# Will this change to a Trainium2 kernel pass its check?

The kernel runs 4 model parts in a row (aimv2, gmlpb, mamba370, rnnt) on the 8 cores of one Trainium2 chip. It is written with Tile and Bass and kept as a source tree under src/, which a build step joins into one file. The check builds it, runs it in the instruction-level simulator with the race detector on, and compares the outputs with a reference. The source before the change passes.

## The change

~~~diff
--- a/src/aimv2/dense.py
+++ b/src/aimv2/dense.py
@@ -1,4 +1,4 @@
-from src.aimv2.down import down_first
+from src.aimv2.down import first_out, first_sums
 from src.aimv2.gate_up import gate_up
 from src.aimv2.project import norm, project
 from src.common.dims import ACT, GELU, LN_EXP, SILU
@@ -35,7 +35,8 @@
         nc.scalar.preload_act_table_set(LN_EXP)
         copied[0].hold(nc.tensor, copied[1])
         k.dve.hold(nc.tensor, ready)
-        *_, ready = down_first(k, 0, k.bank[4])
+        first_sums(k, 0, k.bank[4])
+        ready = first_out(k, 0, k.bank[4])
         turn.tiles([k.bank[b] for b in (5, 7, 3, 6)])
         warm(k, k.bank[0], 4)
         ready = dense_in.norm_in(k, ready, [k.bank[4]])
--- a/src/aimv2/down.py
+++ b/src/aimv2/down.py
@@ -1,33 +1,29 @@
 from src.common.dims import ABC, ALU, D
 from src.common.section import finished
-def down_first(k, n, bank, between=1):
-    nc, pe, dve = k.nc, k.pe, k.dve
-    for f in range(22):
+TILES = 22
+def first_sums(k, n, bank, lo=0, hi=TILES, last_use=False):
+    nc = k.nc
+    for f in range(lo, hi):
         k.stream.ready(nc.tensor, f"down{n}{f // 8}")
-        last = nc.tensor.matmul(bank[0:ABC, :], k["hid"][:, f, 0:ABC], k[f"down{n}{f // 8}"][:, f % 8, :], start=f == 0, stop=f == 21)
-        if f == 21:
-            c = pe(last)
-            for j in range(3):
-                k.stream.release(f"down{n}{j}", pe, c, last=False)
-            pe.hold(nc.vector, c)
-            cols = slice(512 * n, 512 * n + 512)
-            c = dve(nc.vector.tensor_tensor(k["y0_0"][:, cols], bank[0:ABC, :], k["x1_0"][:, cols], ALU.add))
-            finished(k, "y0_0", (dve, c))
-        if f % between == between - 1:
-            yield c if f == 21 else None
-def down_rest(k, bank):
-    nc, pe, dve = k.nc, k.pe, k.dve
-    for f in range(22):
+        last = nc.tensor.matmul(bank[0:ABC, :], k["hid"][:, f, 0:ABC], k[f"down{n}{f // 8}"][:, f % 8, :], start=f == 0, stop=f == TILES - 1)
+    return k.pe(last)
+def first_out(k, n, bank):
+    k.pe.hold(k.nc.vector)
+    cols = slice(512 * n, 512 * n + 512)
+    c = k.dve(k.nc.vector.tensor_tensor(k["y0_0"][:, cols], bank[0:ABC, :], k["x1_0"][:, cols], ALU.add))
+    finished(k, "y0_0", (k.dve, c))
+    return c
+def rest_sums(k, bank):
+    nc = k.nc
+    for f in range(TILES):
         for n in range(2):
             k.stream.ready(nc.tensor, f"down{n}{f // 8}")
-            last = nc.tensor.matmul(bank[D * n:D * n + D, :], k["hid"][:, f, ABC:ABC + D], k[f"down{n}{f // 8}"][:, f % 8, :], start=f == 0, stop=f == 21)
-        if f == 21:
-            c = pe(last)
-            for n in range(2):
-                for j in range(3):
-                    k.stream.release(f"down{n}{j}", pe, c)
-            pe.hold(nc.vector, c)
-            finished(k, "y0_1", (dve, dve(nc.vector.tensor_tensor(k["y0_1"][:], bank[:], k["x1_1"][:], ALU.add))))
-        if f % 2:
-            yield
+            last = nc.tensor.matmul(bank[D * n:D * n + D, :], k["hid"][:, f, ABC:ABC + D], k[f"down{n}{f // 8}"][:, f % 8, :], start=f == 0, stop=f == TILES - 1)
+    c = k.pe(last)
+    for n in range(2):
+        for j in range(3):
+            k.stream.release(f"down{n}{j}", k.pe, c)
+def rest_out(k, bank):
+    k.pe.hold(k.nc.vector)
+    finished(k, "y0_1", (k.dve, k.dve(k.nc.vector.tensor_tensor(k["y0_1"][:], bank[:], k["x1_1"][:], ALU.add))))
 
--- a/src/gmlpb/dense_out.py
+++ b/src/gmlpb/dense_out.py
@@ -1,4 +1,4 @@
-from src.aimv2.down import down_first
+from src.aimv2.down import first_sums
 from src.common.dims import ABC, ALU
 from src.common.feed import warm
 from src.common.section import finished, section
@@ -28,6 +28,5 @@
         warm(k, k.bank[4], 8)
         finished(k, "send4", (dve, norm_in(k, c, k.bank[6])))
         tap_diagonals(k)
-        for _ in down_first(k, 1, k.bank[4], 22):
-            pass
+        first_sums(k, 1, k.bank[7], 10)
 
--- a/src/gmlpb/spatial.py
+++ b/src/gmlpb/spatial.py
@@ -1,5 +1,5 @@
+from src.aimv2.down import first_sums
 from src.common.dims import ABC
-from src.common.feed import warm
 from src.common.section import behind, finished, section
 from src.gmlpb.config import TILE
 def spatial(k):
@@ -26,5 +26,5 @@
         for b in range(4):
             finished(k, f"bank{b}", (pe, pe.n), copied[b])
         behind(k)
-        warm(k, k.bank[4], 10)
+        first_sums(k, 1, k.bank[7], 0, 10)
 
--- a/src/mamba370/mix.py
+++ b/src/mamba370/mix.py
@@ -8,6 +8,7 @@
         k, nc = self.k, self.k.nc
         bank = self.banks[h % 2]
         k.act.hold(nc.tensor, self.exp[h - 2][1] if h > 1 else self.rows)
+        k.dve.hold(nc.tensor, self.columns)
         c = k.pe(nc.tensor.matmul(bank[:], k["heads"][:, h:h + 1].to_broadcast([12, 128]), k["run3"][:], start=True, stop=True))
         self.scaled[h] = (bank, c)
     def fade(self, h):
--- a/src/mamba370/project.py
+++ b/src/mamba370/project.py
@@ -5,7 +5,7 @@
     nc, recv, hT = k.nc, k["recv4"], k["mhT"]
     k.pool(nc.gpsimd.memset(k["pre"][:, :, 0:4], 0.0))
     ready = []
-    for t, (engine, lane) in enumerate(((nc.vector, k.dve), (nc.scalar, k.act), (nc.vector, k.dve), (nc.gpsimd, k.pool))):
+    for t, (engine, lane) in enumerate(((nc.vector, k.dve), (nc.scalar, k.act), (nc.vector, k.dve), (nc.scalar, k.act))):
         copy = engine.copy if engine is nc.scalar else engine.tensor_copy
         ready.append((lane, lane(copy(hT[:, t, 0:480].rearrange("p (i c j) -> p i c j", i=STEPS, c=CORES), recv[:, :, t, 0:A].rearrange("p c (i j) -> p i c j", i=STEPS)))))
     ready.append((k.dve, k.dve(nc.vector.tensor_copy(hT[:, :, 480:512].rearrange("p k (c j) -> p k c j", c=CORES), recv[:, :, :, A:AB].rearrange("p c k j -> p k c j")))))
--- a/src/mamba370/sequence.py
+++ b/src/mamba370/sequence.py
@@ -1,10 +1,11 @@
-from src.aimv2.down import down_rest
-from src.common.feed import Feed, warm
+from src.aimv2.down import first_out, rest_sums
+from src.common.feed import warm
 from src.common.section import behind, finished, section
 from src.mamba370 import link
 from src.mamba370.mix import Mix
 from src.mamba370.project import Project, in_order
 from src.mamba370.steps import running_sum, softplus, step_sizes
+from src.rnnt.loads import biases
 EXP = "exp_and_others"
 def sequence(k):
     nc = k.nc
@@ -12,15 +13,19 @@
         p = Project(k, k.bank[1:3], k.bank[3:5])
         for lane, c in in_order(k):
             lane.hold(nc.tensor, c)
-        ready = step_sizes(k, k.bank[7])
+        ready = step_sizes(k, k.bank[6])
         k.pe.hold(nc.sync)
-        k.stream.issue("mwo10")
+        k.stream.issue("rback0")
         nc.scalar.preload_act_table_set(EXP)
         p.tile(2, nc.vector, k.dve)
         ready = softplus(k, ready)
+        k.dve.hold(nc.sync, first_out(k, 1, k.bank[7]))
+        rows = biases(k, k.io[0])
+        k.stream.issue("mwo10")
         p.tile(3, nc.scalar, k.act)
         p.tile(0, nc.vector, k.dve)
-        mix = Mix(k, k.bank[5:7], running_sum(k, ready, k.bank[7], k.bank[0]))
+        mix = Mix(k, [k.bank[5], k.bank[6]], running_sum(k, ready, k.bank[6], k.bank[0]))
+        k.pool.hold(nc.tensor)
         p.conv(2)
         p.tile(1, nc.scalar, k.act)
         mix.spread(0)
@@ -54,7 +59,8 @@
         mix.join(3)
         mix.product(3, vd)
         end = mix.finish(1, nc.vector, k.dve)
+        finished(k, ["rrow", "bo", "bmd"], (k.io[0], rows))
         finished(k, "send5", (k.dve, end), (k.pool, first))
         behind(k)
-        Feed(down_rest(k, k.bank[0])).drain()
+        rest_sums(k, k.bank[0])
 
--- a/src/rnnt/last.py
+++ b/src/rnnt/last.py
@@ -1,29 +1,27 @@
+from src.aimv2.down import rest_out
 from src.common.dims import LN_EXP, SIGMOID
 from src.common.feed import Feed, warm
 from src.common.section import behind, finished, section
 from src.mamba370 import own
 from src.rnnt.drive import drive
-from src.rnnt.loads import biases
 from src.rnnt.loop import loop
 from src.rnnt.mlp import mlp, residual, statistics
 def last(k):
     nc = k.nc
     with section(k, "last"):
-        rows = biases(k, k.io[2])
         padded = k.pool(nc.gpsimd.memset(k["trC"][:], 0.0))
         nc.scalar.preload_act_table_set(LN_EXP)
         gained, squared = own.gains_out(k)
+        rest_out(k, k.bank[0])
         k.dve.hold(nc.sync, gained[0])
         k.stream.issue("mwo11")
-        first = Feed(own.w_out(k, 0, gained, lambda: k.act.hold(nc.vector, scale), k.bank[0]))
+        first = Feed(own.w_out(k, 0, gained, lambda: k.act.hold(nc.vector, scale), k.bank[2]))
         first.take(4)
         scale = own.sums(k, squared, k.bank[1])
         nc.scalar.preload_act_table_set(SIGMOID)
         first.drain()
         ready = k.dve.n
-        k.io[2].hold(nc.tensor, rows)
         ready = drive(k, ready)
-        k.io[2].hold(nc.vector, rows)
         k.pool.hold(nc.vector, padded)
         k.stream.issue("rup0")
         k.stream.issue("rdn0")
--- a/src/rnnt/plan.py
+++ b/src/rnnt/plan.py
@@ -2,7 +2,7 @@
 from src.common.dims import A, BF16, F32, STEPS
 from src.rnnt.config import DIM, GATES
 PLAN = {
-    "rrow": (W + 16896, [1, GATES], BF16),
+    "rrow": (W, [1, GATES], BF16),
     "rxT": (W + 41760, [128, 4, A], BF16),
     "drive": (W + 42272, [A, 3, DIM], BF16),
     "trT": (W + 45344, [128, STEPS + 1, 128], BF16),
@@ -11,8 +11,8 @@
     "hb": (W + 49184, [128, 128], BF16),
     **{n: (W + 49440 + 512 * i, [128, 128], F32) for i, n in enumerate(("rg", "zg", "ng", "rn", "rn2", "zh", "omz", "nt"))},
     "trC": (W + 53536, [128, 4, 64], BF16),
-    "bo": (W + 19968, [128, 128], BF16),
-    "bmd": (W + 20224, [128, 128], BF16),
+    "bo": (W + 3072, [128, 128], BF16),
+    "bmd": (W + 3328, [128, 128], BF16),
     "x3": (W + 54048, [128, 2, 128], F32),
     "rhn": (W + 55072, [128, 2, 128], BF16),
     "rhT": (W + 55584, [128, 4, 64], BF16),
~~~

## Review

The change moves the first ten down1 sums to spatial and all of them to another bank, moves the biases load earlier to other offsets, and moves one Mamba copy from gpsimd to scalar. Which files does src/ hold, so that placement and section code can be found?

~~~text
$ wc -l src/*
    1 src/NAME
   68 src/aimv2/attend.py
   94 src/aimv2/attention.py
   12 src/aimv2/config.py
   65 src/aimv2/dense.py
   32 src/aimv2/down.py
   42 src/aimv2/gate_up.py
   30 src/aimv2/loads.py
   54 src/aimv2/norm.py
   45 src/aimv2/plan.py
   56 src/aimv2/project.py
   38 src/aimv2/qkv.py
   38 src/aimv2/scores.py
  206 src/build.py
   19 src/common/arena.py
   48 src/common/consts.py
   10 src/common/dims.py
    8 src/common/exchange.py
   23 src/common/feed.py
   15 src/common/flips.py
   36 src/common/kit.py
   29 src/common/lanes.py
   17 src/common/norms.py
   28 src/common/outputs.py
   27 src/common/section.py
   44 src/common/stream.py
   44 src/common/vectors.py
    2 src/gmlpb/config.py
   76 src/gmlpb/dense_in.py
   32 src/gmlpb/dense_out.py
   34 src/gmlpb/loads.py
   23 src/gmlpb/plan.py
   29 src/gmlpb/position.py
   29 src/gmlpb/spatial.py
   26 src/main.py
    3 src/mamba370/config.py
   33 src/mamba370/link.py
   12 src/mamba370/loads.py
   57 src/mamba370/mix.py
   45 src/mamba370/own.py
   39 src/mamba370/plan.py
   49 src/mamba370/project.py
   59 src/mamba370/sequence.py
   47 src/mamba370/steps.py
   23 src/mamba370/weights.py
    2 src/rnnt/config.py
   23 src/rnnt/drive.py
   45 src/rnnt/last.py
   24 src/rnnt/loads.py
   69 src/rnnt/loop.py
  100 src/rnnt/mlp.py
   23 src/rnnt/plan.py
   47 src/schedule.py
 2080 total
~~~

The listing gave the files, with src/mamba370/sequence.py at 59 lines as the centre of the change. In what order does the old sequence section issue its work, and which banks does each step use?

~~~text
$ cat -n src/mamba370/sequence.py | sed -n '1,59p'
1	from src.aimv2.down import down_rest
2	from src.common.feed import Feed, warm
3	from src.common.section import behind, finished, section
4	from src.mamba370 import link
5	from src.mamba370.mix import Mix
6	from src.mamba370.project import Project, in_order
7	from src.mamba370.steps import running_sum, softplus, step_sizes
8	EXP = "exp_and_others"
9	def sequence(k):
10	    nc = k.nc
11	    with section(k, "mamba_sequence"):
12	        p = Project(k, k.bank[1:3], k.bank[3:5])
13	        for lane, c in in_order(k):
14	            lane.hold(nc.tensor, c)
15	        ready = step_sizes(k, k.bank[7])
16	        k.pe.hold(nc.sync)
17	        k.stream.issue("mwo10")
18	        nc.scalar.preload_act_table_set(EXP)
19	        p.tile(2, nc.vector, k.dve)
20	        ready = softplus(k, ready)
21	        p.tile(3, nc.scalar, k.act)
22	        p.tile(0, nc.vector, k.dve)
23	        mix = Mix(k, k.bank[5:7], running_sum(k, ready, k.bank[7], k.bank[0]))
24	        p.conv(2)
25	        p.tile(1, nc.scalar, k.act)
26	        mix.spread(0)
27	        p.conv(3)
28	        mix.fade(0)
29	        mix.spread(1)
30	        p.conv(0)
31	        got, copied = link.links(k, [(k.dve, p.u[3]), (k.act, mix.rows), *p.evac.values()], [k.bank[1], k.bank[2], k.bank[0]])
32	        p.conv(1)
33	        k.dve.hold(nc.tensor, mix.columns)
34	        p.gate(0, k.bank[7])
35	        mix.spread(2)
36	        mix.fade(1)
37	        mix.join(0)
38	        k.dve.hold(nc.tensor, got)
39	        k.act.hold(nc.tensor, copied)
40	        vd = link.values(k, p.u[1], k.bank[1])
41	        mix.acc = k.bank[3:5]
42	        mix.product(0, vd)
43	        mix.fade(2)
44	        mix.spread(3)
45	        mix.join(1)
46	        mix.product(1, vd)
47	        mix.fade(3)
48	        p.gate(1, k.bank[2])
49	        k.stream.release("wf", k.pe, k.pe.n)
50	        mix.join(2)
51	        first = mix.finish(0, nc.gpsimd, k.pool)
52	        mix.product(2, vd)
53	        warm(k, k.bank[0], 4)
54	        mix.join(3)
55	        mix.product(3, vd)
56	        end = mix.finish(1, nc.vector, k.dve)
57	        finished(k, "send5", (k.dve, end), (k.pool, first))
58	        behind(k)
59	        Feed(down_rest(k, k.bank[0])).drain()
~~~

The listing named src/schedule.py with 47 lines. In what order does it run the sections and the sends?

~~~text
$ cat -n src/schedule.py | sed -n '1,47p'
1	from src.aimv2 import loads as aimv2_loads
2	from src.aimv2.attention import attention
3	from src.aimv2.dense import dense
4	from src.common import exchange, outputs, vectors
5	from src.common.dims import AB, ABC
6	from src.common.section import section
7	from src.gmlpb import loads as gmlpb_loads
8	from src.gmlpb.dense_out import dense_out
9	from src.gmlpb.spatial import spatial
10	from src.mamba370 import loads as mamba_loads
11	from src.mamba370.sequence import sequence
12	from src.rnnt.last import last
13	from src.rnnt import loads as rnnt_loads
14	LOADS = [*gmlpb_loads.POSITION, *aimv2_loads.FIRST, *mamba_loads.W_IN, *aimv2_loads.DOWN[0], *gmlpb_loads.W_IN, *gmlpb_loads.W_OUT,
15	         *aimv2_loads.DOWN[1], *mamba_loads.W_OUT[0], *rnnt_loads.GATES, *mamba_loads.W_OUT[1], *rnnt_loads.DENSE]
16	SLOT = [*range(14), 1,
17	        0, 2, 3,
18	        4, 5, 6,
19	        7, 8, 9, 10, 11,
20	        12, 13, 1,
21	        0, 2,
22	        7, 8, 9, 10,
23	        11, 3,
24	        7, 8, 0, 2, 11]
25	def run(k):
26	    outs = k.outs
27	    attention(k)
28	    turn = "R e S t -> S e R t"
29	    exchange.send(k, (k["recv1a"][:], k["send1a"][:], turn), (k["recv1b"][:], k["send1b"][:], turn))
30	    with section(k, "vectors"):
31	        vectors.turn(k, k.bank[4:6])
32	    dense(k)
33	    exchange.send(k, (k["recv2"][:], k["gvn"][:].rearrange("p (s f) -> p s f", s=8), "R t S f -> S t R f"))
34	    spatial(k)
35	    exchange.send(k, (k["recv3"][:], k["send3"][:], "R f S q t -> S f R q t"))
36	    dense_out(k)
37	    exchange.send(k, (k["recv4"][:], k["send4"][:], "R p q l -> S p R q l"))
38	    sequence(k)
39	    exchange.send(k, (k["recv5"][:], k["send5"][:], "R p S f l -> S p R f l"))
40	    y1, first, rest = outputs.gather(k, ("y1_all", k["y1"][:]), ("y0_first", k["y0_0"][:]), ("y0_rest", k["y0_1"][:]))
41	    last(k)
42	    outputs.store(k, outs[1], y1, ABC)
43	    y2, = outputs.gather(k, ("y2_all", k["y2"][:]))
44	    outputs.store(k, outs[0], first, ABC)
45	    outputs.store_last(k, outs[0], rest)
46	    outputs.store(k, outs[2], y2, AB)
47	    outputs.store_halves(k, outs[3], outputs.gather_halves(k, k["y3"]))
~~~

Line 40 of src/schedule.py gathers y0_1 before last(k) at line 41, where the change now writes it. What does outputs.gather read, and when?

~~~text
$ cat -n src/common/outputs.py | sed -n '1,28p'
1	from src.common import exchange
2	from src.common.dims import A, AB, ABC, BF16, CORES, D, SEQ
3	def on_first(k):
4	    return k.tc.If(k.core == 0)
5	def gather(k, *sources):
6	    out = [k.nc.dram_tensor(name, [CORES, *t.shape], BF16) for name, t in sources]
7	    exchange.send(k, *[(g[:], t, "R p f -> S R p f") for g, (_, t) in zip(out, sources)])
8	    return out
9	def store(k, out, g, rows):
10	    start = k.nc.sync.dma_start
11	    with on_first(k):
12	        start(out=out[0:480, :].rearrange("(i c j) f -> c i (j f)", c=CORES, j=SEQ), in_=g[:, 0:A, :].rearrange("c (i j) f -> c i (j f)", j=SEQ))
13	        start(out=out[480:512, :].rearrange("(c r) f -> c r f", c=8), in_=g[:, A:AB, :])
14	        if rows == ABC:
15	            start(out=out[512:768, :].rearrange("(c r) f -> c r f", c=8), in_=g[:, AB:ABC, :])
16	def gather_halves(k, y3):
17	    out = [k.nc.dram_tensor(f"y3_{h}", [CORES, 32, 512], BF16) for h in range(2)]
18	    exchange.send(k, *[(g[:], y3[:, h, :], "R (j t) f -> S R t (j f);j=4") for h, g in enumerate(out)])
19	    return out
20	def store_halves(k, out, halves):
21	    with on_first(k):
22	        for h, g in enumerate(halves):
23	            rows = out[240 * h:240 * h + 240, :].rearrange("(i c j) f -> c i (j f)", c=CORES, j=SEQ)
24	            k.nc.sync.dma_start(out=rows, in_=g[:, 0:30, :].rearrange("c (i j) f -> c i (j f)", j=SEQ))
25	def store_last(k, out, g):
26	    with on_first(k):
27	        for n in range(2):
28	            k.nc.sync.dma_start(out=out[768:1280, 512 * n:512 * n + 512].rearrange("(c r) f -> c r f", c=8), in_=g[:, D * n:D * n + D, :])
~~~

The hazards to look at are y0_1 gathered before it is written, rrow, bo and bmd over a live tile, and bank7 shared with another user. Where do x1, hid, y0_0 and y0_1 lie in the aimv2 plan?

~~~text
$ cat -n src/aimv2/plan.py | sed -n '1,45p'
1	from src.aimv2.config import DIM, T, TILES
2	from src.common.arena import CONST, EXTRA, RECV
3	from src.common.arena import WORK as W
4	from src.common.dims import ABC, BF16, D, F32, OWN
5	XN, PT = 4, 8
6	PLAN = {
7	    "hT": (W, [128, 8, T], BF16),
8	    "wqkv": (W + 20480, [128, 8, 3, 128], BF16),
9	    "qT": (W + 26624, [128, T], BF16),
10	    "kT": (W + 29184, [128, T], BF16),
11	    "v": (W + 31744, [128, 10, 132], BF16),
12	    "garows": (W + 34400, [8, 128], BF16),
13	    "ga": (W + 34400 + 256, [128, 8], F32),
14	    "stats1": (W + 34688, [128, 2, 16], F32),
15	    "junk": (W + 34816, [128, DIM], BF16),
16	    **{f"xn{i}": (W + 36864 + 2048 * i, [128, DIM], BF16) for i in range(XN)},
17	    **{f"xt{i}": (W + 45056 + 2048 * i, [128, DIM], BF16) for i in range(TILES)},
18	    **{f"pT{i}": (W + 38912 + 1024 * i, [128, 512], BF16) for i in range(PT)},
19	    "diag": (W + 47104, [128, 4, 128], BF16),
20	    "nmb0": (W + 48128, [128, 512], BF16),
21	    "nmb1": (W + 49152, [128, 512], BF16),
22	    "mixn": (W + 50176, [128, 4, 128], BF16),
23	    "send1a": (RECV + 14848, [128, 8, ABC], BF16),
24	    "send1b": (EXTRA + 6144, [128, 8, D], BF16),
25	    "mx": (CONST + 5216, [128, 10, 4], F32),
26	    "nm": (CONST + 5376, [128, 10], F32),
27	    "rinv": (CONST + 5440, [128, 12], F32),
28	    "recv1a": (RECV, [128, 8, ABC], BF16),
29	    "recv1b": (RECV + 1536, [128, 8, D], BF16),
30	    "x1_0": (W, [ABC, DIM], F32),
31	    "x1_1": (W + 4096, [128, 512], F32),
32	    "h2_0": (W + 6144, [ABC, DIM], BF16),
33	    "h2_1": (W + 8192, [128, 512], BF16),
34	    "h2T": (W + 9216, [128, 8, OWN], BF16),
35	    "y0_0": (W + 12352, [ABC, DIM], BF16),
36	    "y0_1": (W + 14400, [128, 512], BF16),
37	    "stats2": (W + 15424, [128, 16], F32),
38	    "hid": (W + 32768, [128, 22, OWN], BF16),
39	    "sg0": (W + 39808, [128, 3, OWN], BF16),
40	    "sg1": (W + 40768, [128, 3, OWN], BF16),
41	    "xo_0": (W + 59136, [ABC, DIM], BF16),
42	    "xo_1": (W + 61184, [128, 512], BF16),
43	    "gm_0": (W + 62208, [ABC, DIM], BF16),
44	    "gm_1": (W + 64256, [128, 512], BF16),
45	}
~~~

The change leaves sums in bank7 from spatial through dense_out to the sequence section. Which banks does the present dense_out use, and what does it wait for?

~~~text
$ cat -n src/gmlpb/dense_out.py | sed -n '1,32p'
1	from src.aimv2.down import down_first
2	from src.common.dims import ABC, ALU
3	from src.common.feed import warm
4	from src.common.section import finished, section
5	from src.mamba370.own import norm_in
6	from src.mamba370.weights import tap_diagonals
7	def dense_out(k):
8	    nc, pe, dve = k.nc, k.pe, k.dve
9	    with section(k, "gmlpb_out"):
10	        side, prod, y = k["recv3"][:].rearrange("p c q t -> p (c q) t"), k["prod"], k["y1"]
11	        for h in range(2):
12	            tiles = slice(8 * h, 8 * h + 8)
13	            c = dve(nc.vector.tensor_tensor(prod[:, tiles], side[:, tiles], k["uT"][:, tiles], ALU.mult))
14	            dve.hold(nc.tensor, c)
15	            if h == 0:
16	                dve.hold(nc.sync, c)
17	                k.stream.issue("mwo00")
18	            k.stream.ready(nc.tensor, f"wout{h}")
19	            for u in range(8 * h, 8 * h + 8):
20	                last = nc.tensor.matmul(k.bank[5][0:ABC, :], prod[:, u, :], k[f"wout{h}"][:, u % 8, :], start=u == 0, stop=False)
21	        row = slice(96, 97)
22	        c = pe(nc.tensor.matmul(k.bank[5][0:ABC, :], k["ones"][row, 0:ABC], k["brow"][row, 0:512], start=False, stop=True))
23	        for h in range(2):
24	            k.stream.release(f"wout{h}", pe, c)
25	        pe.hold(nc.vector, c)
26	        c = dve(nc.vector.tensor_tensor(y[:], k.bank[5][0:ABC, :], k["y0_0"][:, 0:512], ALU.add))
27	        finished(k, "y1", (dve, c))
28	        warm(k, k.bank[4], 8)
29	        finished(k, "send4", (dve, norm_in(k, c, k.bank[6])))
30	        tap_diagonals(k)
31	        for _ in down_first(k, 1, k.bank[4], 22):
32	            pass
~~~

Line 40 of schedule.py hands y0_1 to outputs.gather, which passes it to exchange.send at line 7 of outputs.py. rest_out would write y0_1 only in last at line 41. Does send read its sources at once in program order, or does it defer them?

~~~text
$ cat -n src/common/exchange.py | sed -n '1,8p'
1	def send(k, *moves):
2	    with k.tc.collective(replica_groups=[list(range(8))], shared_outs=[m[0] for m in moves], sems=len(moves)) as cc:
3	        for sem, (out, src, pattern) in zip(cc.sems, moves):
4	            pattern, *sizes = pattern.split(";")
5	            how = "rearrange" if "S" in pattern.split("->")[0] else "repeat"
6	            sizes = {name: int(n) for name, n in (s.split("=") for s in sizes)}
7	            count = cc.remote_dma_broadcast_einops(out, src, remote_sem=sem, sizes=sizes or None, **{how: pattern})
8	            cc.wait_inc(sem, count, acquire=[out])
~~~

The aimv2 plan puts y0_1 at W+14400. Which lines of src/ use y0_1, y0_0, bank 7, rrow, bo, bmd and the down functions?

~~~text
$ grep -rnE 'y0_1|y0_0|bank\[7|, 7|"rrow"|"bo"|"bmd"|down_rest|down_first|wpp|x1_0|x1_1|ABC =|AB, ABC|ABC, D' src
src/aimv2/down.py:3:def down_first(k, n, bank, between=1):
src/aimv2/down.py:14:            c = dve(nc.vector.tensor_tensor(k["y0_0"][:, cols], bank[0:ABC, :], k["x1_0"][:, cols], ALU.add))
src/aimv2/down.py:15:            finished(k, "y0_0", (dve, c))
src/aimv2/down.py:18:def down_rest(k, bank):
src/aimv2/down.py:30:            finished(k, "y0_1", (dve, dve(nc.vector.tensor_tensor(k["y0_1"][:], bank[:], k["x1_1"][:], ALU.add))))
src/aimv2/norm.py:6:ON_ACT = (4, 7)
src/aimv2/norm.py:7:ROOTS = ((0, 1), (1, 3), (3, 5), (5, 7), (7, 9), (9, 10))
src/aimv2/config.py:1:from src.common.dims import A, AB, ABC, B, C, D
src/aimv2/config.py:5:CHUNKS = [(0, 512, 3), (512, 512, 7), (1024, 256, 9)]
src/aimv2/config.py:11:GROUP_TOKENS = [(0, ABC), (ABC, D)]
src/aimv2/project.py:7:    x0, x1 = k["x1_0"], k["x1_1"]
src/aimv2/project.py:25:    x0, x1, h0, h1 = k["x1_0"], k["x1_1"], k["h2_0"], k["h2_1"]
src/aimv2/plan.py:30:    "x1_0": (W, [ABC, DIM], F32),
src/aimv2/plan.py:31:    "x1_1": (W + 4096, [128, 512], F32),
src/aimv2/plan.py:32:    "h2_0": (W + 6144, [ABC, DIM], BF16),
src/aimv2/plan.py:35:    "y0_0": (W + 12352, [ABC, DIM], BF16),
src/aimv2/plan.py:36:    "y0_1": (W + 14400, [128, 512], BF16),
src/aimv2/plan.py:41:    "xo_0": (W + 59136, [ABC, DIM], BF16),
src/aimv2/plan.py:43:    "gm_0": (W + 62208, [ABC, DIM], BF16),
src/aimv2/dense.py:1:from src.aimv2.down import down_first
src/aimv2/dense.py:38:        *_, ready = down_first(k, 0, k.bank[4])
src/aimv2/dense.py:39:        turn.tiles([k.bank[b] for b in (5, 7, 3, 6)])
src/aimv2/dense.py:54:        banks = [k.bank[b] for b in (3, 6, 7, 5)]
src/aimv2/attention.py:33:        warm(k, k.bank[7], 8)
src/aimv2/attention.py:66:        attend = Attend(k, scores, [k.bank[b] for b in (2, 3, 6, 7)], k.bank[4:6])
src/aimv2/loads.py:2:from src.common.dims import A, AB, ABC, B, C, D
src/aimv2/loads.py:24:    for out, lo, hi, n in ((abc[A:AB, :], 480, 512, B), (abc[AB:ABC, :], 512, 768, C)):
src/schedule.py:5:from src.common.dims import AB, ABC
src/schedule.py:40:    y1, first, rest = outputs.gather(k, ("y1_all", k["y1"][:]), ("y0_first", k["y0_0"][:]), ("y0_rest", k["y0_1"][:]))
src/common/outputs.py:2:from src.common.dims import A, AB, ABC, BF16, CORES, D, SEQ
src/common/dims.py:8:AB, ABC, OWN = A + B, A + B + C, A + B + C + D
src/gmlpb/dense_in.py:15:    x, st, xn = k["y0_0"], k["gstats"], k["gxn"]
src/gmlpb/plan.py:7:    **{f"wpp{i}": (WPP[i], [ABC, CORES, ABC], BF16) for i in range(8)},
src/gmlpb/plan.py:8:    "y1": (W + 15552, [ABC, DIM], BF16),
src/gmlpb/plan.py:13:    "gxn": (W + 50976, [ABC, DIM], BF16),
src/gmlpb/dense_out.py:1:from src.aimv2.down import down_first
src/gmlpb/dense_out.py:26:        c = dve(nc.vector.tensor_tensor(y[:], k.bank[5][0:ABC, :], k["y0_0"][:, 0:512], ALU.add))
src/gmlpb/dense_out.py:31:        for _ in down_first(k, 1, k.bank[4], 22):
src/gmlpb/loads.py:1:from src.common.dims import A, AB, ABC, CORES, rows_a
src/gmlpb/position.py:1:from src.common.dims import A, AB, ABC, BF16
(63 lines in all)
~~~

The outcome of a gather before its source is written depends on the tools. Which lines of lib/concourse or its stubs speak of reads of unwritten or uninitialised memory?

~~~text
$ grep -rnE 'ninitiali[sz]ed|unwritten|never written|not written|before (it is |being )?writ|read before|no writer|stale' lib/concourse
(library or docs, not printed)
~~~

Send reads its source within a collective at line 2 of exchange.py, before last. Which lines of the libraries say how reads of unwritten or replaced SBUF are caught?

~~~text
$ grep -rnE 'check_uninit|uninitialized_read|another tensor|other tensor|UninitializedRead|overwritten by|poison|genuinely unwritten|no prior write|without a (prior )?writ' lib/concourse
(library or docs, not printed)
~~~

The earlier listing of src/ was cut before src/mamba370, so users of bank 7 and of the biases there, outside sequence.py, remain unseen. Which lines there use bank 7, y0_1 or these tiles?

~~~text
$ grep -rnE 'bank\[|"rrow"|"bo"|"bmd"|y0_|x1_|io\[' src/mamba370
src/mamba370/mix.py:11:        c = k.pe(nc.tensor.matmul(bank[:], k["heads"][:, h:h + 1].to_broadcast([12, 128]), k["run3"][:], start=True, stop=True))
src/mamba370/mix.py:22:            last = nc.vector.tensor_scalar(k["dg"][:, a, :], bank[:, 128 * a:128 * a + 128], rc[:, a, h:h + 1], 0.0, ALU.add, ALU.min)
src/mamba370/mix.py:28:            last = nc.scalar.activation(k[f"fdo{i}"][:, lo:lo + cols], bank[:, 128 * a + 128:512], ACT.Exp, bias=rc[:, a, h:h + 1])
src/mamba370/link.py:6:    ps = bank[:].bitcast(BF16)
src/mamba370/link.py:23:        counts[a] = pe(nc.tensor.matmul(bank[:, at:at + T - t0], k["u"][:, 2, t0:t0 + 128], k["u"][:, 3, t0:T], start=True, stop=True))
src/mamba370/link.py:27:        last = dve(nc.vector.tensor_tensor(k["gtd"][:, a, :], bank[:, at:at + 128], k["causal"][:], ALU.mult))
src/mamba370/link.py:32:        copied = act(nc.scalar.copy(k["gto"][:, lo:lo + n], bank[:, at + 128:at + 128 + n]))
src/mamba370/project.py:20:            last = k.nc.tensor.matmul(bank[0:m, :], k["wf"][:, kt, lo:lo + m], k["mhT"][:, kt, :], start=kt == 0, stop=kt == 3)
src/mamba370/project.py:27:        n = lane(copy(k["pre"][:, f, 4:516], bank[:]))
src/mamba370/project.py:35:            last = nc.tensor.matmul(bank[:], k["dtap"][:, 4 * f + j, :], k["pre"][:, f, 1 + j:513 + j], start=j == 0, stop=j == 3)
src/mamba370/project.py:45:        c = k.act(k.nc.scalar.activation(th[:], bank[:], ACT.Tanh))
src/mamba370/project.py:47:        self.last[self.turned % 2] = n = k.dve(k.nc.vector.scalar_tensor_tensor(out, th[:], 1.0, bank[:], ALU.add, ALU.mult))
src/mamba370/sequence.py:12:        p = Project(k, k.bank[1:3], k.bank[3:5])
src/mamba370/sequence.py:15:        ready = step_sizes(k, k.bank[7])
src/mamba370/sequence.py:23:        mix = Mix(k, k.bank[5:7], running_sum(k, ready, k.bank[7], k.bank[0]))
src/mamba370/sequence.py:31:        got, copied = link.links(k, [(k.dve, p.u[3]), (k.act, mix.rows), *p.evac.values()], [k.bank[1], k.bank[2], k.bank[0]])
src/mamba370/sequence.py:34:        p.gate(0, k.bank[7])
src/mamba370/sequence.py:40:        vd = link.values(k, p.u[1], k.bank[1])
src/mamba370/sequence.py:41:        mix.acc = k.bank[3:5]
src/mamba370/sequence.py:48:        p.gate(1, k.bank[2])
src/mamba370/sequence.py:53:        warm(k, k.bank[0], 4)
src/mamba370/sequence.py:59:        Feed(down_rest(k, k.bank[0])).drain()
src/mamba370/steps.py:10:            last = nc.tensor.matmul(bank[:, 4 * r:4 * r + 4], k["mhT"][:, kt, 128 * r:128 * r + 128], k["wf"][:, kt, DT:DT + 4], start=kt == 0, stop=kt == 3)
src/mamba370/steps.py:12:    c = dve(nc.vector.tensor_tensor(xb[:], bank[:, 0:16].rearrange("p (r h) -> p r h", r=4), wide(k["hdt"][:, 0, :]), ALU.add))
src/mamba370/steps.py:29:    nc.tensor.matmul(bank[:, 16:32], k["causalf"][:], da, start=True, stop=False, skip_group_check=True)
src/mamba370/steps.py:31:        last = nc.tensor.matmul(bank[:, 32 - 4 * r:32], k["onef"][:].to_broadcast([128, 128]), da[:, 0:4 * r], start=False, stop=r == 1, skip_group_check=True)
src/mamba370/steps.py:33:    total = bank[:, 16:32].rearrange("p (r h) -> p r h", r=4)
src/mamba370/steps.py:42:    rows = row_bank[:].bitcast(BF16)
src/mamba370/own.py:24:        last = nc.tensor.matmul(bank[0:AB, 0:1], k["sq"][:, q, :], k["ones"][:, 0:1], start=q == 0, stop=q == 15)
src/mamba370/own.py:27:    c = k.dve(nc.vector.tensor_scalar(st[0:AB, 4:5], bank[0:AB, 0:1], 1 / INNER, None, ALU.mult))
src/mamba370/own.py:35:        last = nc.tensor.matmul(bank[0:AB, :], k["mg"][:, q, :], k[f"mwo{n}{q // 8}"][:, q % 8, :], start=q == 0, stop=q == 15)
src/mamba370/own.py:42:            c = k.dve(nc.vector.scalar_tensor_tensor(k["y2"][:, 512 * n:512 * n + 512], bank[0:AB, :], k["mstats"][0:AB, 5:6], k["y1"][0:AB, :], ALU.mult, ALU.add))
~~~

The listings showed bank 7 named in src/mamba370 only at sequence.py 15, 23 and 34, the latter being the gate. Which words of bass_interp_rust.pyi say whether replaced bytes count as uninitialised?

~~~text
$ grep -rnE 'ninitiali|nwritten|owner|alias|stale|shadow' lib/concourse/bass_interp_rust.pyi
(library or docs, not printed)
~~~

bass_interp_rust.pyi, lines 461 to 463, says that by default, unless the check is switched off, a read raises if its bytes were not written or were last written through a different tensor. Does the run report the gather of y0_1 as a bad read?

## Verdict

1. The change starts the down1 sums in spatial, ends them in dense_out, adds them in sequence, and splits the rest: rest_sums stays in sequence, rest_out moves to last. The biases load earlier.
2. Before, down.py line 30 wrote y0_1 within sequence, so schedule.py line 40 gathered finished data.
3. Now line 40 still gathers y0_1, but rest_out writes it in last, called at line 41. exchange.py line 7 issues the remote DMA from that source within this call, ahead of rest_out in program order. The grep of src/ showed no other y0_1 write before its cut. The simulator stub (lines 461 to 463) says that by default, unless the check is switched off, a read of bytes not written, or last written through a different tensor, raises. This weighs most and should fire.
4. Biases: rrow, bo and bmd, at W to W+3584, overlap x1_0 (W to W+4096), whose last use is first_out; Sync holds on its DVE count before the load. Closed there.
5. Bank 7: besides the sums themselves, dense_out names banks 4, 5 and 6; sequence now uses bank 6 for step_sizes and running_sum, and gate(0) on bank 7 follows the DVE hold on columns, issued after first_out. Likely closed; running_sum's return was not read.
6. Bank 6 reuse by spread(1) is guarded by the new columns hold, with the same limit.
7. The new Sync hold waits on DVE work already issued; a blocking cycle was not seen, but stays partly open.

Forecast: bad read.

## The check

~~~text
tile_stack_aimv2_gmlpb_mamba370_rnnt.py: 51 modules, 1927 lines
E   concourse.bass_interp.WorkerFailure: Worker process crashed during simulation: 1 (exit code 1), 2 (exit code 1), 3 (exit code 1), 5 (exit code 1), 6 (exit code 1), 7 (exit code 1)
E   Worker 1 raised RuntimeError: Attempt to read data for sbuf tensor timed_kernel/y0_1_2745 (id: 181) accessed memory that's potentially conflicting with
E     - timed_kernel/hT_224 (debug: Some(OpDebugInfo(OpDebugInfoData { op_name: None, tensorizer_id: None, filename: Some("tile_stack_aimv2_gmlpb_mamba370_rnnt.py"), lineno: Some(46), bass_funcname: Some("common_arena__Arena.place"), kernel_name: Some("test_tile_stack_aimv2_gmlpb_mamba370_rnnt:timed_kernel"), 
E     - timed_kernel/wpp1_785 (debug: Some(OpDebugInfo(OpDebugInfoData { op_name: None, tensorizer_id: None, filename: Some("tile_stack_aimv2_gmlpb_mamba370_rnnt.py"), lineno: Some(46), bass_funcname: Some("common_arena__Arena.place"), kernel_name: Some("test_tile_stack_aimv2_gmlpb_mamba370_rnnt:timed_kernel"), 
E    [len(self.mem_ids) = 212]
E   caused by RuntimeError: in instruction I-2752: OpDebugInfo(OpDebugInfoData { op_name: None, tensorizer_id: None, filename: Some("tile_stack_aimv2_gmlpb_mamba370_rnnt.py"), lineno: Some(1809), bass_funcname: Some("common_exchange__send"), kernel_name: Some("test_tile_stack_aimv2_gmlpb_mamba370_rnnt:timed_kernel"), 
E   (The other workers' errors are in this exception's `raised`, and on stderr.)
1 failed
~~~

## Finding the cause

The check answered that the gather of y0_1 is the bad read: hT and wpp1 own the bytes. A gather after last would follow rest_out. Which lines of src/rnnt use banks, and do any reuse bank 0 or bank 2 while rest_out or w_out needs them?

~~~text
$ grep -rnE 'bank|hold\(nc.tensor' src/rnnt
src/rnnt/drive.py:6:    dve.hold(nc.tensor, ready)
src/rnnt/drive.py:7:    view, c = flip(k, k.bank[7], k["y2"][0:A, 0:512], A, 4)
src/rnnt/drive.py:8:    dve.hold(nc.tensor, flip_out(k, xT[:], view, c))
src/rnnt/drive.py:10:        ps = k.bank[2 + i]
src/rnnt/last.py:15:        rest_out(k, k.bank[0])
src/rnnt/last.py:18:        first = Feed(own.w_out(k, 0, gained, lambda: k.act.hold(nc.vector, scale), k.bank[2]))
src/rnnt/last.py:20:        scale = own.sums(k, squared, k.bank[1])
src/rnnt/last.py:29:        rest = Feed(own.w_out(k, 1, gained, lambda: None, k.bank[1]))
src/rnnt/last.py:33:                warm(k, k.bank[3], 4)
src/rnnt/loop.py:9:    dve.hold(nc.tensor, ready)
src/rnnt/loop.py:10:    pt = k.bank[TURN][:].bitcast(BF16)
src/rnnt/loop.py:18:    for (bank, gate, lo), (lane, c) in zip(DRIVE, free):
src/rnnt/loop.py:21:            mm(k, k.bank[bank][32 * g:32 * g + 32, lo:lo + 128], k["sel"][0:A, i, :], k["drive"][:, gate, 128 * g:128 * g + 128], True)
src/rnnt/loop.py:29:        lane.hold(nc.tensor, c)
src/rnnt/loop.py:34:        dve.hold(nc.tensor, flipped)
src/rnnt/loop.py:36:        for bank, gate in BACK:
src/rnnt/loop.py:40:                    last = mm(k, k.bank[bank][32 * g:32 * g + 32, 0:128], k["trT"][:, i, 32 * kt:32 * kt + 32], w, False, kt == 3)
src/rnnt/loop.py:41:            done[bank] = pe(last)
src/rnnt/loop.py:43:        r_read = act(nc.scalar.activation(rg[:], k.bank[R][:, 0:128], ACT.Sigmoid))
src/rnnt/loop.py:45:        z_read = act(nc.scalar.activation(zg[:], k.bank[Z][:, 0:128], ACT.Sigmoid))
src/rnnt/loop.py:48:        dve(nc.vector.tensor_tensor(rn[:], rg[:], k.bank[N][:, 0:128], ALU.mult))
src/rnnt/loop.py:50:        n_read = dve(nc.vector.tensor_tensor(rn2[:], rn[:], k.bank[N][:, 128:256], ALU.add))
src/rnnt/mlp.py:13:            out, cols = k.bank[BANK[h]][32 * j:32 * j + 32, 0:128], slice(128 * j, 128 * j + 128)
src/rnnt/mlp.py:22:    dve(nc.vector.tensor_tensor(x3[:, h, :], k.bank[BANK[h]][:, 0:128], k["bo"][:], ALU.add))
src/rnnt/mlp.py:31:    warm(k, k.bank[3], 3)
src/rnnt/mlp.py:32:    dve.hold(nc.tensor)
src/rnnt/mlp.py:33:    c = pe(nc.tensor.matmul(k.bank[1][:, 0:2], k["fold4"][:], rows[:, 0], start=True, stop=True))
src/rnnt/mlp.py:35:    dve(nc.vector.tensor_copy(mean, k.bank[1][:, 0:2]))
src/rnnt/mlp.py:41:    dve.hold(nc.tensor, dve(nc.vector.tensor_tensor(spread, spread, rows[:, 1], ALU.add)))
src/rnnt/mlp.py:42:    c = pe(nc.tensor.matmul(k.bank[1][:, 0:2], k["fold4"][:], spread, start=True, stop=True))
src/rnnt/mlp.py:43:    warm(k, k.bank[3], 4)
src/rnnt/mlp.py:44:    act.hold(nc.vector, rstd(k, st[:, 20:22], k.bank[1][:, 0:2], [(pe, c)]))
src/rnnt/mlp.py:47:    dve.hold(nc.tensor, dve(last))
src/rnnt/mlp.py:48:    ps = k.bank[7][:].bitcast(BF16)
src/rnnt/mlp.py:59:    dve.hold(nc.tensor, ready)
src/rnnt/mlp.py:63:        bank = k.bank[2 + g]
src/rnnt/mlp.py:67:                last = nc.tensor.matmul(bank[:, 64 * i:64 * i + 64], k[f"rup{f // 8}"][:, kt, 128 * (f % 8):128 * (f % 8) + 128], k["rhT"][:, kt], start=kt == 0, stop=kt == 3)
src/rnnt/mlp.py:73:            dve(nc.vector.tensor_tensor(k["rtmp"][:], bank[:, 0:256].rearrange("p (i t) -> p i t", i=4), bias[:, 4 * g:4 * g + 4].unsqueeze(2).to_broadcast([128, 4, 64]), ALU.add))
src/rnnt/mlp.py:79:                last = nc.scalar.activation(out[:, i], bank[:, 64 * i:64 * i + 64], ACT.Relu, bias=bias[:, 4 * g + i:4 * g + i + 1])
src/rnnt/mlp.py:83:    nc, pe, dve, bank = k.nc, k.pe, k.dve, k.bank[6]
(43 lines in all)
~~~

The verdict run named the read in common_exchange send. Whether y2 and y0_rest can share one gather depends on own.py as well: which banks and tiles do gains_out, sums and w_out use in last?

~~~text
$ cat -n src/mamba370/own.py | sed -n '1,45p'
1	from src.common.dims import AB, ACT, ALU
2	from src.common.flips import flip, flip_out
3	from src.common.norms import rstd
4	from src.common.section import finished
5	from src.common.vectors import column
6	from src.mamba370.config import INNER
7	def norm_in(k, ready, bank):
8	    nc, dve, act, y, st = k.nc, k.dve, k.act, k["y1"], k["mstats"]
9	    dve.hold(nc.vector, ready)
10	    c = dve(nc.vector.scalar_tensor_tensor(k["mjunk"][:], y[0:AB, :], 1 / 512, y[0:AB, :], ALU.mult, ALU.mult, accum_out=st[0:AB, 0:1]))
11	    act.hold(nc.vector, rstd(k, st[0:AB, 1:2], st[0:AB, 0:1], [(dve, c)]))
12	    c = dve(nc.vector.tensor_scalar(k["hn"][:], y[0:AB, :], st[0:AB, 1:2], None, ALU.mult))
13	    dve.hold(nc.tensor, c)
14	    view, c = flip(k, bank, k["hn"][:], AB, 4)
15	    return flip_out(k, k["send4"][:], view, c)
16	def gains_out(k):
17	    nc, m, g = k.nc, k["recv5"][:].rearrange("p c f l -> p (c f) l"), column(k, "mamba370_g_o", 16)
18	    gained = [k.dve(nc.vector.tensor_tensor(k["mg"][:, q:q + 8], m[:, q:q + 8], g[:, q:q + 8].unsqueeze(2).to_broadcast([128, 8, AB]), ALU.mult)) for q in (0, 8)]
19	    return gained, k.act(nc.scalar.activation(k["sq"][:], m, ACT.Square))
20	def sums(k, squared, bank):
21	    nc, pe, st = k.nc, k.pe, k["mstats"]
22	    k.act.hold(nc.tensor, squared)
23	    for q in range(16):
24	        last = nc.tensor.matmul(bank[0:AB, 0:1], k["sq"][:, q, :], k["ones"][:, 0:1], start=q == 0, stop=q == 15)
25	    c = pe(last)
26	    pe.hold(nc.vector, c)
27	    c = k.dve(nc.vector.tensor_scalar(st[0:AB, 4:5], bank[0:AB, 0:1], 1 / INNER, None, ALU.mult))
28	    return rstd(k, st[0:AB, 5:6], st[0:AB, 4:5], [(k.dve, c)])
29	def w_out(k, n, gained, scale, bank):
30	    nc, pe = k.nc, k.pe
31	    for q in range(16):
32	        if q % 8 == 0:
33	            k.dve.hold(nc.tensor, gained[q // 8])
34	            k.stream.ready(nc.tensor, f"mwo{n}{q // 8}")
35	        last = nc.tensor.matmul(bank[0:AB, :], k["mg"][:, q, :], k[f"mwo{n}{q // 8}"][:, q % 8, :], start=q == 0, stop=q == 15)
36	        if q == 15:
37	            c = pe(last)
38	            for h in range(2):
39	                k.stream.release(f"mwo{n}{h}", pe, c)
40	            pe.hold(nc.vector, c)
41	            scale()
42	            c = k.dve(nc.vector.scalar_tensor_tensor(k["y2"][:, 512 * n:512 * n + 512], bank[0:AB, :], k["mstats"][0:AB, 5:6], k["y1"][0:AB, :], ALU.mult, ALU.add))
43	            finished(k, "y2", (k.dve, c))
44	        if q % 2:
45	            yield
~~~

The output named send as the reader. Does src/aimv2/down.py now hold rest_sums and rest_out as in the diff, and does rest_out wait for its sums?

~~~text
$ cat -n src/aimv2/down.py | sed -n '1,30p'
1	from src.common.dims import ABC, ALU, D
2	from src.common.section import finished
3	TILES = 22
4	def first_sums(k, n, bank, lo=0, hi=TILES, last_use=False):
5	    nc = k.nc
6	    for f in range(lo, hi):
7	        k.stream.ready(nc.tensor, f"down{n}{f // 8}")
8	        last = nc.tensor.matmul(bank[0:ABC, :], k["hid"][:, f, 0:ABC], k[f"down{n}{f // 8}"][:, f % 8, :], start=f == 0, stop=f == TILES - 1)
9	    return k.pe(last)
10	def first_out(k, n, bank):
11	    k.pe.hold(k.nc.vector)
12	    cols = slice(512 * n, 512 * n + 512)
13	    c = k.dve(k.nc.vector.tensor_tensor(k["y0_0"][:, cols], bank[0:ABC, :], k["x1_0"][:, cols], ALU.add))
14	    finished(k, "y0_0", (k.dve, c))
15	    return c
16	def rest_sums(k, bank):
17	    nc = k.nc
18	    for f in range(TILES):
19	        for n in range(2):
20	            k.stream.ready(nc.tensor, f"down{n}{f // 8}")
21	            last = nc.tensor.matmul(bank[D * n:D * n + D, :], k["hid"][:, f, ABC:ABC + D], k[f"down{n}{f // 8}"][:, f % 8, :], start=f == 0, stop=f == TILES - 1)
22	    c = k.pe(last)
23	    for n in range(2):
24	        for j in range(3):
25	            k.stream.release(f"down{n}{j}", k.pe, c)
26	def rest_out(k, bank):
27	    k.pe.hold(k.nc.vector)
28	    finished(k, "y0_1", (k.dve, k.dve(k.nc.vector.tensor_tensor(k["y0_1"][:], bank[:], k["x1_1"][:], ALU.add))))
~~~

The output left open who else lies on y0_1 in the time between rest_out and a later gather. Which tiles are placed at W+12352 to W+15999 in src/?

~~~text
$ grep -rnE 'W \+ 1[2-5][0-9]{3}\b|y0_1|y0_rest' src
src/aimv2/down.py:28:    finished(k, "y0_1", (k.dve, k.dve(k.nc.vector.tensor_tensor(k["y0_1"][:], bank[:], k["x1_1"][:], ALU.add))))
src/aimv2/plan.py:35:    "y0_0": (W + 12352, [ABC, DIM], BF16),
src/aimv2/plan.py:36:    "y0_1": (W + 14400, [128, 512], BF16),
src/aimv2/plan.py:37:    "stats2": (W + 15424, [128, 16], F32),
src/schedule.py:40:    y1, first, rest = outputs.gather(k, ("y1_all", k["y1"][:]), ("y0_first", k["y0_0"][:]), ("y0_rest", k["y0_1"][:]))
src/gmlpb/plan.py:5:WPP = [W + 12352, W + 13888, W + 16640, W + 18176, *(EXTRA + 1536 * i for i in range(4))]
src/gmlpb/plan.py:8:    "y1": (W + 15552, [ABC, DIM], BF16),
~~~

The collective in exchange.send takes sems equal to the number of moves. The stage drive comes after first.drain in last; which waits does it place on PE before it writes its banks?

~~~text
$ cat -n src/rnnt/drive.py | sed -n '1,23p'
1	from src.common.dims import A
2	from src.common.flips import flip, flip_out
3	def drive(k, ready):
4	    nc, pe, act, dve = k.nc, k.pe, k.act, k.dve
5	    xT, out = k["rxT"], k["drive"]
6	    dve.hold(nc.tensor, ready)
7	    view, c = flip(k, k.bank[7], k["y2"][0:A, 0:512], A, 4)
8	    dve.hold(nc.tensor, flip_out(k, xT[:], view, c))
9	    for i, gate in enumerate((0, 2, 1)):
10	        ps = k.bank[2 + i]
11	        k.stream.ready(nc.tensor, "rin0", "rin1")
12	        for kt in range(4):
13	            nc.tensor.matmul(ps[0:A, :], xT[:, kt, :], k[f"rin{kt // 2}"][:, kt % 2, gate, :], start=kt == 0, stop=False)
14	        c = pe(nc.tensor.matmul(ps[0:A, :], k["ones"][0:1, 0:A], k["rrow"][:, 512 * gate:512 * gate + 512], start=False, stop=True))
15	        if i == 1:
16	            pe.hold(nc.vector, c)
17	            dve(nc.vector.tensor_copy(out[:, i, :], ps[0:A, :]))
18	        else:
19	            pe.hold(nc.scalar, c)
20	            act(nc.scalar.copy(out[:, i, :], ps[0:A, :]))
21	    for h in range(2):
22	        k.stream.release(f"rin{h}", pe, c)
23	    return [(dve, dve.n), (act, act.n)]
~~~

own.py, drive.py and last.py showed that gains_out puts nothing on PE, w_out uses bank 2 and then bank 1, and drive holds PE on a DVE count taken after rest_out. Parts of src/rnnt and src/aimv2 remain unread. Does the gather of y0_1 after last read what rest_out wrote?

The check names y0_1, read by the remote DMA of exchange.send, on bytes last written through hT and wpp1. Before the change, down_rest wrote y0_1 inside sequence, ahead of the gather at src/schedule.py line 40. The change split it: rest_sums stays in sequence, but rest_out, the only writer of y0_1 in src/, is called at line 15 of src/rnnt/last.py, and last(k) stands at line 41 of schedule.py. So y0_rest is sent before y0_1 has a value. Line 40 was not moved with the write. The patch sends y0_rest with y2_all at line 43, behind last and ahead of store_last, and leaves rest_out in last as the change wanted.

~~~diff
--- a/src/schedule.py
+++ b/src/schedule.py
@@ -37,10 +37,10 @@
     exchange.send(k, (k["recv4"][:], k["send4"][:], "R p q l -> S p R q l"))
     sequence(k)
     exchange.send(k, (k["recv5"][:], k["send5"][:], "R p S f l -> S p R f l"))
-    y1, first, rest = outputs.gather(k, ("y1_all", k["y1"][:]), ("y0_first", k["y0_0"][:]), ("y0_rest", k["y0_1"][:]))
+    y1, first = outputs.gather(k, ("y1_all", k["y1"][:]), ("y0_first", k["y0_0"][:]))
     last(k)
     outputs.store(k, outs[1], y1, ABC)
-    y2, = outputs.gather(k, ("y2_all", k["y2"][:]))
+    y2, rest = outputs.gather(k, ("y2_all", k["y2"][:]), ("y0_rest", k["y0_1"][:]))
     outputs.store(k, outs[0], first, ABC)
     outputs.store_last(k, outs[0], rest)
     outputs.store(k, outs[2], y2, AB)
~~~

The kernel likely passes: y0_1 is written by rest_out before the gather reads it. The weaker spots are the early biases load over x1_0 and the reuse of banks 6 and 7 in sequence, whose counts were not all read.

~~~text
tile_stack_aimv2_gmlpb_mamba370_rnnt.py: 51 modules, 1927 lines
Relative error of output 0 in the simulator: 3.386e-03
Relative error of output 1 in the simulator: 5.304e-03
Relative error of output 2 in the simulator: 7.124e-03
Relative error of output 3 in the simulator: 8.391e-03
1 passed
~~~

The fix was run again with one part left out at a time (lines of the changed kernel):
- src/schedule.py:40: needed; without it: E   ValueError: Tensor name 'y0_rest' already used (TensorDebugInfo(tensor_name='y0_rest', format='NHC', shape=VecI64([8, 128, 512])))
- src/schedule.py:43: needed; without it: E   NameError: name 'rest' is not defined

## Why

The change splits the old down_rest: rest_sums is called in src/mamba370/sequence.py, while rest_out, which writes y0_1, is called in src/rnnt/last.py. In src/schedule.py, line 40 still gathered y0_1 as y0_rest, ahead of last(k) at line 41. The read in exchange.send therefore came before that write; the check of the changed kernel named y0_1 and, as conflicting, hT and wpp1. With rest_out left in last and y0_rest gathered with y2_all at line 43, the kernel passed. The two runs differ in the place of that gather and in the collective it shares; they do not separate the two, but the message fits the place. In these runs, the gather of y0_1 failed ahead of the section that writes y0_1, and held behind it.

Read before the verdict: src/mamba370/sequence.py:1-59, src/schedule.py:1-47, src/common/outputs.py:1-28, src/aimv2/plan.py:1-45, src/gmlpb/dense_out.py:1-32, src/common/exchange.py:1-8.
